# Will this change to a Trainium2 kernel pass its check?

The kernel runs 4 model parts in a row (lintf, samvit, mingru, tinystar) on the 8 cores of one Trainium2 chip. It is written with Tile and Bass and kept as a source tree under src/, which a build step joins into one file. The check builds it, runs it in the instruction-level simulator with the race detector on, and compares the outputs with a reference. The source before the change passes.

## The change

~~~diff
--- a/src/common/kit.py
+++ b/src/common/kit.py
@@ -10,6 +10,6 @@
         self.tc, self.nc, self.ins, self.outs = tc, tc.nc, ins, outs
         nc = tc.nc
         self.pe, self.act, self.dve, self.pool, self.sp = nc.tensor, nc.scalar, nc.vector, nc.gpsimd, nc.sync
-        self.t, self.banks, self.w, self.slot_of = {}, [], {}, {}
+        self.t, self.banks, self.w, self.slot_of, self.filler = {}, [], {}, {}, None
         self.sems = {name: tc.alloc_semaphore(f"lane_{name}") for name in ("pe", "act", "dve", "pool", "vectors", "vectors_pool")}
 
--- a/src/common/mm.py
+++ b/src/common/mm.py
@@ -6,10 +6,24 @@
             pe.wait(*marks[0])
         inst = pe.engine.matmul(out, lhsT, rhs, start=i == 0, stop=i == len(mms) - 1)
     return pe.count(inst, last)
+class Filler:
+    def __init__(self, chains):
+        self.todo = [(mm, i == 0, i == len(c) - 1) for c in map(list, chains) for i, mm in enumerate(c)]
+        self.marks = []
+    def put(self, s, n):
+        some = bool(self.todo)
+        for (out, lhsT, rhs), first, last in self.todo[:n]:
+            inst = s.pe.engine.matmul(out, lhsT, rhs, start=first, stop=last)
+            if last:
+                self.marks.append(s.pe.count(inst))
+        del self.todo[:n]
+        return some
 def idle(k, s, n, b, after=()):
     s.pe.wait(*after)
     ones, out = k.t["ones"], k.banks[b]
-    for i in range(n):
+    while n and k.filler and k.filler.put(s, 4):
+        n -= 1
+    for _ in range(n):
         inst = s.pe.engine.matmul(out[:, :], ones[:], ones[:, 0:1].broadcast_to([128, 512]), start=True, stop=True)
     if n:
         s.pe.count(inst, [out])
--- a/src/lintf/plan.py
+++ b/src/lintf/plan.py
@@ -31,7 +31,7 @@
 ]
 TP, COLS, K, V, STATE, Q, TOTAL = (0, 1, 4, 5), 7, 2, 3, (4, 5), 6, 7
 REST = {
-    1: dict(den=0, num=1, out=2, norm=(3, 4), ring=(5, 6, 7), rows=0),
+    1: dict(den=0, num=1, out=2, norm=(3, 4), ring=(7, 5, 6), rows=0),
     0: dict(den=0, num=1, out=2, norm=(3, 0), ring=(1, 2, 3), rows=0),
 }
 
--- a/src/samvit/bias.py
+++ b/src/samvit/bias.py
@@ -29,12 +29,17 @@
     for i in range(PAIRS):
         s.dve.tensor_scalar(sel[:, i, :], select[:], k.t["sam_bpair"][:, i : i + 1], None, OP.mult)
     s.holds(row, win, select, sel, k.t["sam_bpair"])
-def build(k, s):
-    win, sel, pb = k.t["sam_bwin"], k.t["sam_bsels"], k.t["sam_pb"]
-    for g, copy in enumerate((s.act.copy, s.dve.tensor_copy)):
-        out = bank(k, plan.BIAS[g], [P, 3, P])
-        mms = [(out[:, i, :], sel[:, 3 * g + i, PAD - 8 * a : PAD - 8 * a + P], win[:, :, PAD - 8 * a : PAD - 8 * a + 64]) for i in range(3) for a in range(SHIFTS)]
-        m = mm.chain(s.pe, mms)
-        copy(pb[:, 3 * g : 3 * g + 3, :], out, after=[m], last=[k.banks[plan.BIAS[g]]])
-    s.holds(win, sel, pb)
+def filler(k):
+    win, sel = k.t["sam_bwin"], k.t["sam_bsels"]
+    window = lambda a: win[:, :, PAD - 8 * a : PAD - 8 * a + 64]
+    placed = lambda j, a: sel[:, j, PAD - 8 * a : PAD - 8 * a + P]
+    outs = [bank(k, b, [P, 3, P]) for b in plan.BIAS]
+    return mm.Filler([[(outs[g][:, i, :], placed(3 * g + i, a), window(a)) for i in range(3) for a in range(SHIFTS)] for g in range(2)])
+def collect(k, s, ring):
+    k.filler.put(s, len(k.filler.todo))
+    for g, m in enumerate(k.filler.marks):
+        b = plan.BIAS[g]
+        ring.free(b, s.dve.tensor_copy(k.t["sam_pb"][:, 3 * g : 3 * g + 3, :], bank(k, b, [P, 3, P]), after=[m], last=[k.banks[b]]))
+    s.holds(k.t["sam_bwin"], k.t["sam_bsels"], k.t["sam_pb"])
+    k.filler = None
 
--- a/src/samvit/plan.py
+++ b/src/samvit/plan.py
@@ -35,7 +35,7 @@
     ("odd", "sam_rows", [64, 768], BF, "sam_q"),
     ("odd", "lin_rows0", [64, 512], BF, "sam_pt"),
 ]
-BIAS = (0, 2)
+BIAS = (5, 6)
 NORM_A, K, V, Q = (4, 5), 6, (7, 4), 5
 S, PT, DEN, MIX = (6, 7), (4, 5), 0, 1
 OUT, NORM_M = 2, (3, 0)
--- a/src/schedule.py
+++ b/src/schedule.py
@@ -55,17 +55,17 @@
         query.run(k, s)
     with section(k, "sam_bias_in") as s:
         sam_bias.prepare(k, s)
-    with section(k, "sam_bias") as s:
-        sam_bias.build(k, s)
     vectors.load(k, "samvit", k.pool)
     vectors.load(k, "mingru", k.pool)
     with section(k, "cols_lintf") as s:
         vectors.columns(k, s, "lintf", 2)
+    k.filler = sam_bias.filler(k)
     with section(k, "lin_attend1") as s:
         x2 = lin_second.output(k, s, 1, mix.mixed(k, s, 1, mix.state(k, s)))
         ready = lin_second.normed(k, s, 1, *x2)
         tables.use(k, "gelu")
         ring = Ring(*lin_plan.REST[1]["ring"])
+        sam_bias.collect(k, s, ring)
         lin_second.down(k, s, ring, 1, x2[0], lin_second.up(k, s, ring, ready))
     tables.use(k, "ln_exp")
     with section(k, "cols_samvit") as s:
~~~

## Review

The change moves the samvit bias matmuls into the section lin_attend1, on banks 5 and 6. Which sections, ring set-up and table switches does src/schedule.py put around that section?

~~~text
$ cat -n src/schedule.py | sed -n '1,80p'
1	from contextlib import ExitStack
2	from src import outputs, setup
3	from src.common import arena, consts, exchange, rows, tables, vectors
4	from src.common.kit import Kit
5	from src.common.ring import Ring
6	from src.common.section import section
7	from src.common.stream import Stream
8	from src.lintf import loads as lin_loads
9	from src.lintf import mix, norm_in, query, state
10	from src.lintf import plan as lin_plan
11	from src.lintf import second as lin_second
12	from src.mingru import gates, own, stats
13	from src.mingru import loads as min_loads
14	from src.mingru import plan as min_plan
15	from src.mingru import second as min_second
16	from src.samvit import attention as sam_attention
17	from src.samvit import bias as sam_bias
18	from src.samvit import loads as sam_loads
19	from src.samvit import plan as sam_plan
20	from src.samvit import project_in
21	from src.samvit import second as sam_second
22	from src.tinystar import attention as tin_attention
23	from src.tinystar import keys as tin_keys
24	from src.tinystar import loads as tin_loads
25	from src.tinystar import plan as tin_plan
26	from src.tinystar import queries
27	from src.tinystar import second as tin_second
28	SLOTS = 16
29	FLAT = "p a b -> p (a b)"
30	ORDER = [*range(16), 0, 6, 7, 8, 9, 10, 11, 12, 13, 1, 2]
31	PLANS = (consts.PLAN, vectors.PLAN, lin_plan.TENSORS, sam_plan.TENSORS, min_plan.TENSORS, tin_plan.TENSORS)
32	def run(tc, ins, outs):
33	    with ExitStack() as es:
34	        k = Kit(tc, ins, outs)
35	        es.enter_context(arena.placed(k, PLANS, SLOTS, min_plan.APART))
36	        k.gathers = outputs.gathers(k)
37	        es.enter_context(exchange.opened(k, k.gathers))
38	        es.enter_context(tc.manual_schedule())
39	        groups = [*lin_loads.loads(ins), *sam_loads.loads(ins), *min_loads.loads(ins), *tin_loads.loads(ins)]
40	        groups[16:16] = [tin_loads.past(ins, "k"), tin_loads.past(ins, "v")]
41	        take = Stream(k, groups, ORDER).take
42	        setup.first(k, take)
43	        take(2)
44	        setup.zeros(k)
45	        lintf(k, take)
46	        samvit(k, take)
47	        mingru(k, take)
48	        tinystar(k, take)
49	def lintf(k, take):
50	    with section(k, "lin_in") as s:
51	        state.run(k, s, norm_in.run(k, s, norm_in.stats(k, s)))
52	    exchange.all_gather(k, "state", k.t["lin_parts"][:], k.t["lin_part"][:].rearrange(FLAT), "R p c -> S p R c")
53	    take(7, sent="lin_part")
54	    with section(k, "lin_q") as s:
55	        query.run(k, s)
56	    with section(k, "sam_bias_in") as s:
57	        sam_bias.prepare(k, s)
58	    with section(k, "sam_bias") as s:
59	        sam_bias.build(k, s)
60	    vectors.load(k, "samvit", k.pool)
61	    vectors.load(k, "mingru", k.pool)
62	    with section(k, "cols_lintf") as s:
63	        vectors.columns(k, s, "lintf", 2)
64	    with section(k, "lin_attend1") as s:
65	        x2 = lin_second.output(k, s, 1, mix.mixed(k, s, 1, mix.state(k, s)))
66	        ready = lin_second.normed(k, s, 1, *x2)
67	        tables.use(k, "gelu")
68	        ring = Ring(*lin_plan.REST[1]["ring"])
69	        lin_second.down(k, s, ring, 1, x2[0], lin_second.up(k, s, ring, ready))
70	    tables.use(k, "ln_exp")
71	    with section(k, "cols_samvit") as s:
72	        vectors.columns(k, s, "samvit", 3)
73	def first_half_mixed(k):
74	    with section(k, "lin_mixed0") as s:
75	        mix.mixed(k, s, 0)
76	def first_half_output(k):
77	    with section(k, "lin_output0") as s:
78	        lin_second.output(k, s, 0, None)
79	def first_half_norm(k):
80	    with section(k, "lin_norm0") as s:
~~~

schedule.py lines 58 to 69 show the old build right after prepare, before cols_lintf; the change issues it during lin_attend1. What are the waits and counts of a section?

~~~text
$ cat -n src/common/section.py | sed -n '1,80p'
1	from contextlib import contextmanager
2	NAMES = ("pe", "act", "dve", "pool")
3	class Lane:
4	    def __init__(self, name, engine, sem, done):
5	        self.engine, self.sem, self.done, self.n, self.passed = engine, sem, done, 0, {}
6	        self.serial = name == "pool"
7	    def wait(self, *marks):
8	        for lane, n in filter(None, marks):
9	            if self.passed.get(id(lane), 0) < n:
10	                self.engine.wait_ge(lane.sem, n)
11	                self.passed[id(lane)] = n
12	    def count(self, inst, last=()):
13	        inst.then_inc(self.sem, 1)
14	        self.n += 1
15	        if last:
16	            self.done.setdefault((self.sem, self.n), []).extend(t[:] for t in last)
17	        return self, self.n
18	    def __getattr__(self, name):
19	        call = getattr(self.engine, name)
20	        def counted(*args, after=(), last=(), **kw):
21	            self.wait(*after, (self, self.n) if self.serial else None)
22	            return self.count(call(*args, **kw), last)
23	        return counted
24	class Section:
25	    def __init__(self, k):
26	        self.done, self.held = {}, []
27	        self.lanes = [Lane(n, getattr(k, n), k.sems[n], self.done) for n in NAMES]
28	        self.pe, self.act, self.dve, self.pool = self.lanes
29	    def holds(self, *tensors):
30	        self.held += [t[:] for t in tensors]
31	    def close(self):
32	        for lane in self.lanes:
33	            if lane.n:
34	                self.done.setdefault((lane.sem, lane.n), []).extend(self.held)
35	@contextmanager
36	def section(k, name):
37	    s = Section(k)
38	    with k.tc.tile_critical(name=name, done=s.done):
39	        yield s
40	        s.close()
~~~

How do chain and idle wait and count, and when does an idle matmul record a mark?

~~~text
$ cat -n src/common/mm.py | sed -n '1,40p'
1	def chain(pe, mms, after=(), last=()):
2	    mms = list(mms)
3	    pe.wait(*after)
4	    for i, (out, lhsT, rhs, *marks) in enumerate(mms):
5	        if marks:
6	            pe.wait(*marks[0])
7	        inst = pe.engine.matmul(out, lhsT, rhs, start=i == 0, stop=i == len(mms) - 1)
8	    return pe.count(inst, last)
9	def idle(k, s, n, b, after=()):
10	    s.pe.wait(*after)
11	    ones, out = k.t["ones"], k.banks[b]
12	    for i in range(n):
13	        inst = s.pe.engine.matmul(out[:, :], ones[:], ones[:, 0:1].broadcast_to([128, 512]), start=True, stop=True)
14	    if n:
15	        s.pe.count(inst, [out])
16	        s.holds(ones)
17	def transposes(pe, pairs, ident, after=(), last=()):
18	    pe.wait(*after)
19	    for out, in_ in pairs:
20	        inst = pe.engine.transpose(out, in_, ident)
21	    return pe.count(inst, last)
22	def features(out, w, x, kts, mts, ready=None):
23	    for kt in kts:
24	        for i, m in enumerate(mts):
25	            yield (out(m), w(kt, m), x(kt), ready(kt)) if ready and i == 0 else (out(m), w(kt, m), x(kt))
26	def column_blocks(w, per):
27	    return lambda kt, m: w[m // per][:, kt, m % per * 128 : (m % per + 1) * 128]
28	def row_blocks(w, per):
29	    return lambda kt, m: w[kt // per][:, kt % per, m * 128 : (m + 1) * 128]
~~~

The changed collect passes the mark of each tensor_copy to ring.free. What do Ring.take and Ring.free do with a mark, and in which order are banks handed out?

~~~text
$ cat -n src/common/ring.py | sed -n '1,40p'
1	class Ring:
2	    def __init__(self, *banks):
3	        self.banks, self.at, self.credit = banks, 0, {}
4	    def take(self):
5	        b = self.banks[self.at % len(self.banks)]
6	        self.at += 1
7	        return b, self.credit.get(b, ())
8	    def free(self, b, mark):
9	        self.credit[b] = [mark]
10	        return mark
~~~

The filler runs inside lin_second's phases. Which banks do output, normed, up and down use, where do they idle, and which readers do they wait for?

~~~text
$ cat -n src/lintf/second.py | sed -n '1,80p'
1	from src.common import gelu, mm, norm, project
2	from src.common.kit import OP, P
3	from src.lintf import plan
4	from src.lintf.config import EPS, HT, KT, N, WIDTH
5	def output(k, s, half, mixed):
6	    b = plan.REST[half]
7	    x, mix, x2, x2b = k.t["lin_x"], k.t["lin_mix"], k.t["lin_x2"], k.t["lin_x2b"]
8	    residual = lambda m: (x[:, m * P : (m + 1) * P], k.t["ident"][:, half * N : half * N + N])
9	    w = mm.column_blocks([k.w["lin_wo"]], KT)
10	    out, m = project.project(k, s, b["out"], w, lambda kt: mix[:, kt, :], KT, KT, N, "lintf_b_o", residual, ready=lambda kt: [mixed])
11	    mm.idle(k, s, half, b["norm"][0])
12	    xb, xf = project.split_sum(k, s, "lin", out, b["out"], [m])
13	    s.holds(x, mix, x2, x2b, k.t["ident"], k.t["vec_lintf"], k.slot_of["lin_wo"])
14	    return xf, xb
15	def normed(k, s, half, xf, xb):
16	    b, x2, x2b = plan.REST[half], k.t["lin_x2"], k.t["lin_x2b"]
17	    idle = (3 * half, 4 * half, b["ring"][0])
18	    ready = norm.feature_norm(k, s, "lin", x2[:], x2b[:], k.t["lin_hn"], range(KT), WIDTH, EPS, "lintf_g_m", "lintf_b_m", b["norm"], (xf, xb), idle)
19	    s.holds(x2, x2b, *(k.t["lin_" + n] for n in ("sq", "c", "t", "rstd", "hn")), k.t["ones"], k.t[EPS], k.t["cols_lintf"])
20	    return ready
21	def up(k, s, ring, ready=(None,) * KT):
22	    h, hid = k.t["lin_hn"], k.t["lin_hid"]
23	    w = mm.column_blocks([k.w["lin_up0"], k.w["lin_up1"]], 8)
24	    marks = gelu.up(k, s, ring, lambda kt: h[:, kt, :], ready, w, KT, HT, N, "lintf_b_mup", hid)
25	    s.holds(h, hid, k.t["ident"], k.t["vec_lintf"], k.slot_of["lin_up0"], k.slot_of["lin_up1"])
26	    return marks
27	def down(k, s, ring, half, xf=None, ready=(None,) * HT):
28	    hid, y = k.t["lin_hid"], k.t[f"lin_y{half}"]
29	    w = mm.row_blocks([k.w["lin_down0"], k.w["lin_down1"]], 8)
30	    for _, b, out, m in gelu.down(k, s, ring, hid, ready, w, HT, KT, N, "lintf_b_mdown"):
31	        m = ring.free(b, s.dve.tensor_tensor(y[:], out, k.t["lin_x2"][:], OP.add, after=[m, xf], last=[k.banks[b]]))
32	    s.holds(hid, y, k.t["lin_x2"], k.t["ident"], k.t["vec_lintf"], k.slot_of["lin_down0"], k.slot_of["lin_down1"])
33	    return m
~~~

The section also runs mix.state and mix.mixed. Which banks and idle slots do they use?

~~~text
$ cat -n src/lintf/mix.py | sed -n '1,80p'
1	from src.common import mm, norm
2	from src.common.arena import bank
3	from src.common.kit import OP, P
4	from src.lintf import plan
5	from src.lintf.config import DEN_EPS, KT, N
6	def state(k, s):
7	    parts, sbd = k.t["lin_parts"], k.t["lin_sbd"]
8	    tot = bank(k, plan.TOTAL, [P, KT, 65])
9	    m = mm.chain(s.pe, ((tot.rearrange("p a b -> p (a b)"), k.t["ident"][:], parts[:, r, :]) for r in range(8)))
10	    ksum = s.dve.tensor_copy(k.t["lin_ksum"][:], tot[:, :, 64:65], after=[m])
11	    top = s.act.copy(sbd[0:64, :, 0:64], tot[0:64, :, 0:64], after=[ksum])
12	    low = s.dve.tensor_copy(sbd[64:128, :, 64:128], tot[64:128, :, 0:64])
13	    s.holds(parts, sbd, k.t["lin_ksum"], k.t["ident"], k.banks[plan.TOTAL])
14	    return ksum, top, low
15	def mixed(k, s, half, state=(None, None, None)):
16	    b = plan.REST[half]
17	    q, qk, r, mix = k.t["lin_q"], k.t["lin_qk"], k.t["lin_r"], k.t["lin_mix"]
18	    cols = slice(half * N, half * N + N)
19	    m = s.dve.tensor_tensor(qk[:], q[:, :, cols], k.t["lin_ksum"][:].broadcast_to([P, KT, N]), OP.mult, after=[state[0]])
20	    den, num = bank(k, b["den"], [P, KT * N]), bank(k, b["num"], [P, KT, N])
21	    m = mm.chain(s.pe, [(den, k.t["ones_bd"][:], qk[:].rearrange("p a b -> p (a b)"))], after=[m])
22	    n = mm.chain(s.pe, ((num[:, i, :], k.t["lin_sbd"][:, i, :], q[:, i, cols]) for i in range(KT)), after=state[1:])
23	    flat = r[:].rearrange("p a b -> p (a b)")
24	    mm.idle(k, s, 3 * half, b["out"])
25	    m = norm.reciprocal(k, s, flat, den, DEN_EPS, [m], last=[k.banks[b["den"]]])
26	    m = s.dve.tensor_tensor(mix[:], num, r[:], OP.mult, after=[m, n], last=[k.banks[b["num"]]])
27	    s.holds(q, qk, r, mix, k.t["lin_sbd"], k.t["lin_ksum"], k.t["ones_bd"], k.t[DEN_EPS])
28	    return m
~~~

What does the lintf plan place, and which banks does it name?

~~~text
$ cat -n src/lintf/plan.py | sed -n '1,50p'
1	from src.common.kit import BF, F32, P
2	TENSORS = [
3	    ("even", "lin_x", [P, 512], BF),
4	    ("even", "lin_st", [P, 6], F32),
5	    ("even", "lin_mv", [P, 2], F32),
6	    ("even", "lin_rs", [P, 1], F32),
7	    ("even", "lin_xn", [P, 512], BF),
8	    ("even", "lin_h", [P, 4, P], BF),
9	    ("even", "lin_min", [P, 512], F32),
10	    ("even", "lin_k", [P, 512], BF),
11	    ("even", "lin_v", [P, 4, 129], BF),
12	    ("even", "lin_part", [P, 4, 65], BF),
13	    ("recv", "lin_parts", [P, 8, 260], BF),
14	    ("even", "lin_q", [P, 4, P], BF),
15	    ("even", "lin_sbd", [P, 4, P], BF),
16	    ("even", "lin_ksum", [P, 4, 1], F32),
17	    ("even", "lin_qk", [P, 4, 64], BF),
18	    ("even", "lin_r", [P, 4, 64], F32, "lin_xn"),
19	    ("even", "lin_mix", [P, 4, 64], BF),
20	    ("even", "lin_x2", [P, 4, 64], F32),
21	    ("even", "lin_x2b", [P, 4, 64], BF, "lin_xn"),
22	    ("even", "lin_sq", [P, 4, 64], BF),
23	    ("even", "lin_c", [P, 4, 64], F32, "lin_k"),
24	    ("even", "lin_t", [P, 4, 64], F32, "lin_v"),
25	    ("even", "lin_rstd", [P, 64], F32, "lin_part"),
26	    ("even", "lin_hn", [P, 4, 64], BF),
27	    ("even", "lin_hid", [P, 16, 64], BF, "lin_min"),
28	    ("even", "lin_y0", [P, 4, 64], BF),
29	    ("even", "lin_y1", [P, 4, 64], BF),
30	    ("even", "lin_rows1", [64, 512], BF, "lin_h"),
31	]
32	TP, COLS, K, V, STATE, Q, TOTAL = (0, 1, 4, 5), 7, 2, 3, (4, 5), 6, 7
33	REST = {
34	    1: dict(den=0, num=1, out=2, norm=(3, 4), ring=(5, 6, 7), rows=0),
35	    0: dict(den=0, num=1, out=2, norm=(3, 0), ring=(1, 2, 3), rows=0),
36	}
~~~

Open hazards: bank 5 or 6 still read when the filler writes it; bank 7 as first ring bank; accumulation groups left open between other matmuls; a mark per bank given twice; sam_bwin and sam_bsels reused early; marks reaching wrong counts. The ring is used by gelu.up and gelu.down. Which engine reads each ring bank, in which order, and with which done marks?

~~~text
$ cat -n src/common/gelu.py | sed -n '1,70p'
1	from src.common import mm, vectors
2	from src.common.arena import bank
3	from src.common.kit import ACT, P
4	def up(k, s, ring, h, ready, w, kts, hts, n, bias, hid):
5	    per, out = 512 // n, []
6	    for lo in range(0, hts, per):
7	        ms, (b, credit) = range(lo, min(lo + per, hts)), ring.take()
8	        hp = bank(k, b, [P, len(ms), n])
9	        mms = [vectors.bias_mm(k, hp[:, m - lo, :], bias, m, n) for m in ms]
10	        mms += mm.features(lambda m: hp[:, m - lo, :], w, h, range(kts), ms, lambda kt: [ready[kt]])
11	        m = mm.chain(s.pe, mms, after=credit)
12	        m = s.act.activation(hid[:, lo : lo + len(ms), :], hp, ACT.Gelu_apprx_tanh, after=[m], last=[k.banks[b]])
13	        out += [ring.free(b, m)] * len(ms)
14	    return out
15	def down(k, s, ring, hid, ready, w, hts, mts, n, bias=None, bias_n=None, parts=1):
16	    per = mts // parts
17	    for lo in range(0, mts, per):
18	        ms, (b, credit) = range(lo, lo + per), ring.take()
19	        out = bank(k, b, [P, per, n])
20	        mms = list(mm.features(lambda m: out[:, m - lo, :], w, lambda kt: hid[:, kt, :], range(hts), ms, lambda kt: [ready[kt]]))
21	        nb = bias_n or n
22	        mms += [vectors.bias_mm(k, out[:, m - lo, 0:nb], bias, m, nb) for m in ms] if bias else []
23	        yield lo, b, out, mm.chain(s.pe, mms, after=credit)
~~~

feature_norm receives an idle triple from second.py line 17. Where does norm.py put its idle matmuls, and which waits stand there?

~~~text
$ cat -n src/common/norm.py | sed -n '1,80p'
1	from src.common import mm, vectors
2	from src.common.arena import bank
3	from src.common.kit import ACT, OP, P
4	def spread(ap, n, m):
5	    return ap.unsqueeze(1).broadcast_to([P, n, m])
6	def inverse_root(k, s, out, var, scale, eps, after, last=()):
7	    m = s.act.activation(out, var, ACT.Ln, bias=k.t[eps][:], scale=scale, after=after, last=last)
8	    return s.act.activation(out, out, ACT.Exp, scale=-0.5, after=[m])
9	def reciprocal(k, s, out, in_, eps, after, last=()):
10	    m = s.act.activation(out, in_, ACT.Ln, bias=k.t[eps][:] if eps else 0.0, after=after, last=last)
11	    return s.act.activation(out, out, ACT.Exp, scale=-1.0, after=[m])
12	def affine(s, who, out, in_, g, b, after):
13	    if who == "act":
14	        return s.act.activation(out, in_, ACT.Identity, bias=b, scale=g, after=after)
15	    return s.dve.tensor_scalar(out, in_, g, b, OP.mult, OP.add, after=after)
16	def feature_norm(k, s, tag, x, xb, h, kts, width, eps, gain, shift, banks, after, idle=(0, 0, 0)):
17	    _, nd, n = x.shape
18	    nk = len(kts)
19	    sq, t, rstd = k.t[f"{tag}_sq"], k.t[f"{tag}_t"], k.t[f"{tag}_rstd"]
20	    src, m = x, after[0]
21	    if shift is not None:
22	        tot = bank(k, banks[0], [P, n])
23	        m = mm.chain(s.pe, ((tot, k.t["ones"][:], xb[:, kt, :]) for kt in kts), after=[after[1]])
24	        src = k.t[f"{tag}_c"][:]
25	        m = s.dve.scalar_tensor_tensor(src, spread(tot, nd, n), -1.0 / width, x, OP.mult, OP.add, after=[m, after[0]], last=[k.banks[banks[0]]])
26	        mm.idle(k, s, idle[0], banks[1])
27	    centred = m
28	    m = s.act.activation(sq[:], src, ACT.Square, after=[m])
29	    var = bank(k, banks[1], [P, n])
30	    m = mm.chain(s.pe, ((var, k.t["ones"][:], sq[:, kt, :]) for kt in kts), after=[m], last=[sq])
31	    mm.idle(k, s, idle[1], idle[2])
32	    for lo, hi in ((0, nd), (nd, nk)):
33	        if hi > lo:
34	            g = s.dve.tensor_tensor(t[:, lo:hi, :], src[:, kts[lo] : kts[lo] + hi - lo, :], vectors.spread(k, gain, lo, hi, n), OP.mult, after=[centred])
35	    m = inverse_root(k, s, rstd[:], var, 1.0 / width, eps, [m], last=[k.banks[banks[1]]])
36	    out = h if shift is None else t
37	    m = s.dve.tensor_tensor(out[:, 0:nk, :], t[:, 0:nk, :], spread(rstd[:], nk, n), OP.mult, after=[m, g])
38	    if shift is not None:
39	        m = s.dve.tensor_tensor(h[:, 0:nk, :], t[:, 0:nk, :], vectors.spread(k, shift, 0, nk, n), OP.add, after=[m])
40	    return [m] * nk
~~~

Filler matmuls, 4 per idle unit, come to (3 + 1 + 3 + 4) x 4 = 44 of 2 x 3 x 8 = 48, so collect issues 4. No line yet showed tile_critical's contract; each lane starts at 0 per section. Which pages in docs describe done and repeated entries?

~~~text
$ grep -rnE 'done=|`done`|has_written|start=True|start flag' docs
(library or docs, not printed)
~~~

The grep pointed to docs/trainium-docs/programming-models/02-tile.md, lines 118 to 160, and to 02-psum.md, line 169. What does a section wait for at entry, when is a tile under several keys finished, and how are semaphore counts reset?

~~~text
$ cat -n docs/trainium-docs/programming-models/02-tile.md | sed -n '116,172p'
(library or docs, not printed)
~~~

02-psum.md, lines 156 to 173, states the group check. Is it kept per bank, so that an open group in bank 5 or 6 tolerates starts in other banks?

~~~text
$ cat -n docs/trainium-docs/memories/02-psum.md | sed -n '156,174p'
(library or docs, not printed)
~~~

02-tile.md, lines 141 to 157, gives waits for operands at body instructions, all keys for a tile, and counts from section entry; 02-psum.md, line 169, keeps groups per bank and 32-partition quadrant. Does the changed kernel pass the check?

## Verdict

1. The change issues the samvit bias matmuls in lin_attend1, on banks 5 and 6, and turns the ring to (7, 5, 6).
2. Earlier users of banks 5 and 6, and the writers of sam_bwin and sam_bsels, are in earlier sections. Tile orders body operands after them (02-tile.md 151 to 153). The old build relied on the same rule.
3. Accumulation: the group check is per bank and 32-partition quadrant (02-psum.md 169), so starts in other banks do not touch an open group. Idle units are 3 + 1 + 3 + 4 = 11, so 44 of 48 matmuls; collect issues 4. No ones matmul is left over for banks 2, 3, 4 or 7. Group 0 closes before group 1 starts.
4. Risk that weighs most, ring reuse: up takes 7, then 5 (lin_hid has 16 chunks, 8 per bank), down takes 6. Banks 5 and 6 carry the copies of collect as credit (ring.py 7 to 10, gelu.py 11 and 23). Bank 7 has no credit, but mix.py 21 and 22 make PE wait for ksum, top and low, which are its readers.
5. Counts: the filler marks go through pe.count in program order. DVE waits for marks that PE reaches without later DVE work, so no cycle appears.
6. Done: banks 5 and 6 stand under two keys; all must be reached (02-tile.md 147). sam_bwin, sam_bsels and sam_pb are held to the section's end.

Forecast: passes.

## The check

~~~text
tile_stack_lintf_samvit_mingru_tinystar.py: 50 modules, 1527 lines
Relative error of output 0 in the simulator: 2.576e-03
Relative error of output 1 in the simulator: 3.557e-03
Relative error of output 2 in the simulator: 4.698e-03
Relative error of output 3 in the simulator: 5.223e-03
1 passed
~~~

## What the pass rests on

The changed kernel passed. Safety seems to rest most on the ring credits that collect stores for banks 5 and 6. Does the check fail once the two copies into sam_pb give no credit?

The mark that collect passes to ring.free makes the later gelu.up chain on bank 5 and the gelu.down chain on bank 6 wait on PE for the DVE copies into sam_pb. The marks in ready come from DVE work issued before these copies, and the gelu activations wait for PE, so neither covers them. Without the credit, PE may write bank 5 while DVE still reads it. The race detector should report PE's write of bank 5 against DVE's read, even where the simulated times happen to keep the two apart.

~~~diff
--- a/src/samvit/bias.py
+++ b/src/samvit/bias.py
@@ -39,7 +39,7 @@
     k.filler.put(s, len(k.filler.todo))
     for g, m in enumerate(k.filler.marks):
         b = plan.BIAS[g]
-        ring.free(b, s.dve.tensor_copy(k.t["sam_pb"][:, 3 * g : 3 * g + 3, :], bank(k, b, [P, 3, P]), after=[m], last=[k.banks[b]]))
+        s.dve.tensor_copy(k.t["sam_pb"][:, 3 * g : 3 * g + 3, :], bank(k, b, [P, 3, P]), after=[m], last=[k.banks[b]])
     s.holds(k.t["sam_bwin"], k.t["sam_bsels"], k.t["sam_pb"])
     k.filler = None
 
~~~

Data race: the run likely ends with a RaceCondition between a PE matmul of gelu.up into bank 5 and the DVE tensor_copy of collect that reads bank 5.

~~~text
tile_stack_lintf_samvit_mingru_tinystar.py: 50 modules, 1527 lines
E   concourse.bass_interp.WorkerRaceCondition: Worker process crashed during simulation: 1 (exit code 1), 2 (exit code 1), 3 (exit code 1), 4 (exit code 1), 5 (exit code 1), 6 (exit code 1), 7 (exit code 1), 8 (exit code 1)
E   Worker 1 raised bass_rust.PsumBankConflict: PSUM bank conflict (core 0): PE WRITE(bank5) and the earlier DVE READ(bank5) both use PSUM bank 5, partitions 0-31, and nothing orders them: the earlier instruction is DVE instruction #50 and engine PE is only synchronized with DVE instructions through #49. Two engines may not access one 2048-byte PSUM bank within the same 32-partition quadrant at the same time, reads included and whether or not their bytes overlap (here partitions 0-127 on DVE and 0-127 on PE): the bank is one single-ported RAM per partition and the hardware does not arbitrate. On trn2 the NEFF runs to completion and NRT reports TRAINIUM_NC_ERROR_TYPE_PSUM_COLLISION (NRT_EXEC_COMPLETED_WITH_ERR, code 1004), a colliding read can return corrupted data and a colliding Activation or DVE write is mostly dropped; measured for every pairing of a PE write, an Activation read or write and a DVE read or write in one block, clean across quadrants and across banks. Order the two with a semaphore wait, or put them on different banks. (neuron-cc's scheduler fences such pairs, in a p
E   Prior Instruction I-713 : DVE TensorCopy wait:S[lane_pe]>=21 out=[dt.bfloat16@timed_kernel/sam_pb_138_set:[[768, 128], [1, 384]]] in=[dt.float32@bank5_set:[[512, 128], [1, 384]]]  update:S[lane_dve]++1 layer=timed_kernel
E   Current Instruction I-759 :  PE Matmult out=[dt.float32@bank5_set:[[512, 128], [1, 64]]] in=[dt.bfloat16@timed_kernel/ident_94_set+24:[[128, 128], [0, 64]], dt.bfloat16@timed_kernel/vec_lintf_101_set:[[128, 128], [1, 128]]] start_tensor_calc=True stop_tensor_calc=False tile_size=(128, 128) tile_position=(0, 0)  layer=timed_kernel
E   Prior READ AP: PhysicalAccessPattern(ap=[[512, 128], [1, 384]], offset=0, dtype=dt.float32, dynamic_ap_info=None, memref='bank5', memsetref='bank5_set', shape_register=None, bass_ap=None)
E   Current WRITE AP: PhysicalAccessPattern(ap=[[512, 128], [1, 64]], offset=0, dtype=dt.float32, dynamic_ap_info=None, memref='bank5', memsetref='bank5_set', shape_register=None, bass_ap=None)
E   Prior Instruction Traceback:
E     File "test_sim_stack_lintf_samvit_mingru_tinystar.py", line 1161, in test_tile_stack_lintf_samvit_mingru_tinystar
E       _rtest()
E     File "test_sim_stack_lintf_samvit_mingru_tinystar.py", line 867, in test_tile_stack_lintf_samvit_mingru_tinystar
E       _ret = tile_stack_lintf_samvit_mingru_tinystar_kernel(tc, ins, outs)
E     File "src/main.py:6, in tile_stack_lintf_samvit_mingru_tinystar_kernel
E       schedule__run(tc, ins, outs)
E     File "src/schedule.py:45, in schedule__run
E       schedule__lintf(k, take)
E     File "src/schedule.py:68, in schedule__lintf
E       samvit_bias__collect(k, s, ring)
E     File "src/samvit/bias.py:42, in samvit_bias__collect
E       s.dve.tensor_copy(k.t["sam_pb"][:, 3 * g : 3 * g + 3, :], common_arena__bank(k, b, [common_kit__P, 3, common_kit__P]), after=[m], last=[k.banks[b]])
E     File "src/common/section.py:22, in counted
E       return self.count(call(*args, **kw), last)
E   Current Instruction Traceback:
E     File "test_sim_stack_lintf_samvit_mingru_tinystar.py", line 1161, in test_tile_stack_lintf_samvit_mingru_tinystar
E       _rtest()
E     File "test_sim_stack_lintf_samvit_mingru_tinystar.py", line 867, in test_tile_stack_lintf_samvit_mingru_tinystar
E       _ret = tile_stack_lintf_samvit_mingru_tinystar_kernel(tc, ins, outs)
E     File "src/main.py:6, in tile_stack_lintf_samvit_mingru_tinystar_kernel
E       schedule__run(tc, ins, outs)
E     File "src/schedule.py:45, in schedule__run
E       schedule__lintf(k, take)
E     File "src/schedule.py:69, in schedule__lintf
E       lintf_second__down(k, s, ring, 1, x2[0], lintf_second__up(k, s, ring, ready))
E     File "src/lintf/second.py:24, in lintf_second__up
E       marks = common_gelu__up(k, s, ring, lambda kt: h[:, kt, :], ready, w, lintf_config__KT, lintf_config__HT, lintf_config__N, "lintf_b_mup", hid)
E     File "src/common/gelu.py:11, in common_gelu__up
E       m = common_mm__chain(s.pe, mms, after=credit)
E     File "src/common/mm.py:7, in common_mm__chain
E       inst = pe.engine.matmul(out, lhsT, rhs, start=i == 0, stop=i == len(mms) - 1)
E   (The other workers' errors are in this exception's `raised`, and on stderr.)
1 failed
~~~

## Why

In src/samvit/bias.py, collect copies banks 5 and 6 into sam_pb on DVE and stores each copy's mark through ring.free. With the ring (7, 5, 6), gelu.up's second chain takes bank 5 and gelu.down takes bank 6; before each, PE waits for that bank's mark on lane_dve. This version passed. With both credits removed, worker 1 raised PsumBankConflict: PE was synchronized with DVE only through instruction #49, and the copy that reads bank 5 was #50. The runs do not isolate the bank 6 credit, the group flags or the holds. To carry away: in lin_attend1, the order held where PE waited for DVE's earlier read of a bank before writing that bank again, and failed at bank 5 where that wait was gone.

Read before the verdict: src/schedule.py:1-80, src/common/section.py:1-80, src/common/mm.py:1-40, src/common/ring.py:1-40, src/lintf/second.py:1-80, src/lintf/mix.py:1-80, src/lintf/plan.py:1-50, src/common/gelu.py:1-70, src/common/norm.py:1-80, docs/trainium-docs/programming-models/02-tile.md:116-172, docs/trainium-docs/memories/02-psum.md:156-174.
